# Will this change to a Trainium2 kernel pass its check?

The kernel runs 3 model parts in a row (stable3, qwenmoe, mobilellm) on the 8 cores of one Trainium2 chip. It is written with Tile and Bass and kept as a source tree under src/, which a build step joins into one file. The check builds it, runs it in the instruction-level simulator with the race detector on, and compares the outputs with a reference. The source before the change passes.

## The change

~~~diff
--- a/src/common/arena.py
+++ b/src/common/arena.py
@@ -3,13 +3,13 @@
 from src.common.kit import BF16, F32
 FIXED = {
     "tab32": ([128, WIDTH], F32), "tab16": ([128, WIDTH], BF16), "place": ([128, 4, 96], BF16), "minus_half": ([128, 12], F32),
-    "gain2": ([128, 16], F32), "gates": ([128, 4, 96], F32), "ga": ([128, 2], F32), "gm": ([128, 2], F32), "turn": ([128, 128], BF16),
+    "gain2": ([128, 16], F32), "gates": ([128, 4, 96], F32), "ga": ([128, 2], F32), "gm": ([128, 2], F32), "turn": ([128, 2, 2, 64], BF16),
     "stat": ([128, 64], F32),
     "x_all": ([96, 2560], BF16), "hid1": ([128, 7, 96], BF16), "y0": ([128, 512], BF16), "hid2": ([128, 12, 96], BF16),
     "y0_0": ([96, 512], BF16), "y0_1": ([96, 512], BF16), "y0_2": ([96, 512], BF16), "y0_3": ([96, 512], BF16), "part_o": ([96, 512], BF16),
     "got2": ([96, 896], BF16), "gots": ([96, 4, 144], BF16), "y1r": ([48, 2, 144], BF16), "got_o": ([96, 512], BF16), "y1b": ([64, 448], BF16), "y0r": ([32, 512], BF16),
     "qkv_tail": ([16, 1920], BF16), "xt": ([128, 2, 48], BF16), "xm": ([128, 2, 48], F32), "xg": ([128, 2, 48], BF16), "sq3": ([128, 2, 48], F32),
-    "p": ([128, 193], F32), "pb": ([128, 193], BF16), "pt": ([96, 2, 128], BF16), "dg": ([128, 120], BF16), "pn": ([6, 120], BF16),
+    "p": ([128, 194], F32), "pb": ([128, 4, 2, 48], BF16), "pt": ([96, 4, 128], BF16), "dg": ([128, 120], BF16), "pn": ([6, 120], BF16),
     "mt": ([64, 18, 6], BF16), "x2": ([128, 2, 48], F32), "sq4": ([128, 2, 48], F32),
     "pay": ([128, 2, 48], BF16), "ss_row": ([1, 48], F32), "rdiag": ([48, 48], F32), "r4": ([128, 48], F32), "gate4": ([128, 144], F32), "up4": ([128, 144], F32),
     "silu4": ([128, 144], F32), "hid4": ([128, 3, 48], BF16), "y2": ([48, 144], BF16),
@@ -20,7 +20,7 @@
 ZONES = {
     "low": {
         "z1": (0, [96, 2560], BF16), "ht1": (5120, [128, 20, 96], BF16), "silu1": (8960, [128, 672], F32), "part1": (11648, [96, 2048], BF16),
-        "kt": (0, [128, 18, 194], BF16), "sparse": (7008, [128, 18 * 38], BF16), "pq": (11840, [112, 962], BF16),
+        "kt": (0, [128, 36, 97], BF16), "even": (7008, [128, 36 * 32], BF16), "odd": (9312, [128, 36 * 32], BF16), "pq": (11840, [112, 962], BF16),
     },
     "high": {
         "turn_parts": (1408, [128, 2, 128], F32), "place32": (4480, [128, 4, 96], F32),
--- a/src/common/consts.py
+++ b/src/common/consts.py
@@ -1,5 +1,5 @@
 import numpy as np
-MAIN = {"ident": 128, "fold12": 32, "own6": 6}
+MAIN = {"ident": 128, "fold12": 32, "own6": 6, "parity": 2}
 SMALL = {"fold6": 32, "rows18": 128}
 MADE = {"ones": 128, "eighth": 96, "twice48": 48}
 AT, WIDTH = {}, 0
@@ -16,6 +16,7 @@
         "ident": p == q,
         "fold12": (p // 48 * 6 + p % 6 == q) & (p < 96),
         "own6": scored(p, q),
+        "parity": p % 32 // 3 % 2 == q,
         "fold6": p % 6 == q % 32,
         "rows18": scored(q, p % 6),
     }
--- a/src/common/vectors.py
+++ b/src/common/vectors.py
@@ -22,7 +22,7 @@
     nc, mem, pool = kit.nc, kit.mem, kit.lines["pool"]
     for ap in (kit.c32["ones"], kit.c16["ones"]):
         pool.inc(nc.gpsimd.memset(ap, 1.0))
-    for name in ("ga", "gm"):
+    for name in ("ga", "gm", "turn"):
         pool.inc(nc.gpsimd.memset(mem[name][:], 0.0))
     pool.wait(nc.gpsimd, pool.inc(nc.gpsimd.memset(mem["place32"][:], 0.0)))
     core = nc.gpsimd.partition_id()
@@ -60,7 +60,10 @@
             nc.vector.tensor_copy(out=mem[("ga", "gm")[c // 2]][:n, c % 2:c % 2 + 1], in_=bank[TURN][:n, 64 + c:65 + c])
         nc.vector.tensor_copy(out=mem["gain2"][:].rearrange("p (c j) -> p c j", j=4), in_=bank[TURN][:, 80:96].rearrange("p (j c) -> p c j", j=4))
         dve.wait(nc.vector, made)
-        dve.inc(nc.vector.tensor_tensor(out=mem["turn"][:], in0=parts[:, 0], in1=parts[:, 1], op=ALU.add))
+        for g in range(2):
+            own = slice(64 * g, 64 * g + 64)
+            twice = [parts[own, k, own].rearrange("p (o f) -> p o f", o=1).broadcast_to([64, 2, 64]) for k in range(2)]
+            dve.inc(nc.vector.tensor_tensor(out=mem["turn"][own, g], in0=twice[0], in1=twice[1], op=ALU.add))
         pe.wait(nc.scalar, third)
         act.inc(nc.scalar.copy(out=mem["gates"][:, 0:3, :].rearrange("p e t -> p (e t)"), in_=bank[GATES][:, 0:288]))
         lines["place"].wait(nc.scalar, lines["place"].total)
--- a/src/mobilellm/attend.py
+++ b/src/mobilellm/attend.py
@@ -1,30 +1,30 @@
 from src.common.evacuate import deal, ends
 from src.common.lines import section
 from src.mobilellm import queries, softmax
-from src.mobilellm.config import E, FLIP, MIX, PAIRS, PN, ROT, SCORES, SEQ, SS, V, row_of
+from src.mobilellm.config import E, FLIPS, MIX, PN, ROT, SCORES, SEQ, SLOTS, SS, V, row_of
 def mix(kit, shown):
     nc, mem, stream = kit.nc, kit.mem, kit.stream
     v = stream.wait(nc.tensor, "mo_v0")
-    shown[0][0].wait(nc.tensor, shown[0][1])
     ps = mem.bank[MIX]
-    for i in range(PAIRS):
-        for g in range(2):
-            for s in range(2):
-                nc.tensor.matmul(ps[64 * g:64 * g + 64, 3 * i:3 * i + 3], lhsT=v[:, 2 * i + g, E * s:E * s + E],
-                                 rhs=mem["pt"][:, s, row_of(i) + 3 * g:row_of(i) + 3 * g + 3], start=i == 0 and s == 0, stop=False,
-                                 skip_group_check=True, tile_position=(0, 64 * g))
-    shown[1][0].wait(nc.tensor, shown[1][1])
-    pn = mem["pn"][:, 0:108].rearrange("c (b g h) -> c g b h", b=SEQ, g=6)
-    cols = ps[:, 0:54].rearrange("p (b m h) -> p m b h", b=SEQ, m=3)
+    for x in range(SLOTS):
+        if x % 2 == 0:
+            shown[x // 2][0].wait(nc.tensor, shown[x // 2][1])
+        for c, m, d in ((c, m, d) for c in range(3) for m in range(3) for d in range(2)):
+            i, at = 3 * (2 * c + d) + m, 18 * c + 6 * m
+            nc.tensor.matmul(ps[64 * d:64 * d + 64, at:at + 6], lhsT=v[:, i, E * x:E * x + E], rhs=mem["pt"][:, x, row_of(i):row_of(i) + 6],
+                             start=x == at == 0, stop=False, skip_group_check=True, tile_position=(0, 64 * d))
+    shown[2][0].wait(nc.tensor, shown[2][1])
+    pn = mem["pn"][:, 0:108].rearrange("q (c d n h) -> q d n c h", c=3, d=2, n=6)
+    cols = ps[:, 0:54].rearrange("p (c n h) -> p n c h", c=3, n=6)
     for n in range(6):
-        m, g = divmod(n, 2)
-        mm = nc.tensor.matmul(cols[64 * g:64 * g + 64, m], lhsT=mem["v_new"][:SEQ, E * n:E * n + E], rhs=pn[:, n], start=False, stop=n >= 4,
-                              skip_group_check=True, tile_position=(0, 64 * g))
+        for d in range(2):
+            mm = nc.tensor.matmul(cols[64 * d:64 * d + 64, n], lhsT=mem["v_new"][:SEQ, E * n:E * n + E], rhs=pn[:, d, n], start=False, stop=n == 5,
+                                  skip_group_check=True, tile_position=(0, 64 * d))
     stream.free(mm, "mo_v0")
-    cols = ps[:, 0:54].rearrange("p (b m h) -> p m h b", b=SEQ, m=3)
-    heads = mem["mt"][:].rearrange("p (m g h) b -> p m g h b", m=3, g=2)
+    cols = ps[:, 0:54].rearrange("p (c k) -> p k c", c=3)
+    heads = mem["mt"][:].rearrange("p k (c d) -> p d k c", c=3)
     done = (kit.lines["freed"], stream.count_of("mo_v0"))
-    return deal(kit, [(*done, heads[:, :, g], cols[64 * g:64 * g + 64]) for g in range(2)])
+    return deal(kit, [(*done, heads[:, d], cols[64 * d:64 * d + 64]) for d in range(2)])
 def run(kit):
     mem = kit.mem
     with section(kit, "mo_attend") as sec:
@@ -33,8 +33,8 @@
         queries.values(kit, tokens_rooted)
         kit.fill.take(5)
         shown = softmax.turn(kit, *softmax.probabilities(kit, scored, rooted))
-        names = ("gq", "stat", "v_new", "qt", "turn", "sparse", "kt", "p", "pb", "pt", "dg", "pn", "mt", "tab16", "tab32", "minus_half")
+        names = ("gq", "stat", "v_new", "qt", "turn", "even", "odd", "kt", "p", "pb", "pt", "dg", "pn", "mt", "tab16", "tab32", "minus_half")
         mixed = mix(kit, shown)
         kit.fill.ends(sec)
-        ends(sec, mixed, *(mem[t] for t in names), *(mem.bank[b] for b in {V, SS, FLIP, ROT, SCORES, MIX, PN}))
+        ends(sec, mixed, *(mem[t] for t in names), *(mem.bank[b] for b in {V, SS, *FLIPS, ROT, SCORES, MIX, PN}))
 
--- a/src/mobilellm/config.py
+++ b/src/mobilellm/config.py
@@ -4,7 +4,8 @@
 HEADS_ALL = GROUPS * HEADS
 PAIRS = SEQ * GROUPS // 2
 BAND = 5
-PITCH = 38
+PITCH = 32
+SLOTS = 4
 KEYS = 193
 NEW = 96
 TILES = 9
@@ -21,6 +22,7 @@
 KEY_FLIP = ((0, 1), (3, 4))
 KEY_PARTS = (10, 8)
 V, SS, FLIP, ROT, SCORES, MIX, PN = 1, 2, 4, 7, 0, 2, 1
+FLIPS = (4, 3)
 def both(ap):
     return ap[:, 0:128].rearrange("p (i t) -> p i t", i=2)[:, :, 0:48]
 def loads_project(ins):
@@ -32,12 +34,12 @@
         at += width
     return out
 def loads_past(ins, name):
-    src, out, first = ins[f"mobilellm_{name}_past"].rearrange("b g (p h) e -> p (b g) (h e)", h=2), [], 0
+    src, out, first = ins[f"mobilellm_{name}_past"][:, :, :, :].flatten().rearrange("(i p f) -> p i f", p=96, f=SLOTS * E), [], 0
     for n, pairs in enumerate(KEY_PARTS if name == "k" else (PAIRS,)):
-        step, rows = (pairs, 2 * pairs) if name == "k" else (pairs // 2, 2 * pairs)
-        out.append(Load(f"mo_{name}{n}", [96, rows, 128], lambda t, first=first, step=step, rows=rows:
-                        [(t[:, i:i + step], src[:, first + i:first + i + step]) for i in range(0, rows, step)]))
-        first += rows
+        step = pairs // 2
+        out.append(Load(f"mo_{name}{n}", [96, pairs, SLOTS * E], lambda t, first=first, step=step, pairs=pairs:
+                        [(t[:, i:i + step], src[:, first + i:first + i + step]) for i in range(0, pairs, step)]))
+        first += pairs
     return out
 def loads_out(ins):
     src = ins["mobilellm_w_o"].rearrange("(k p) n -> p k n", p=E)
--- a/src/mobilellm/keys.py
+++ b/src/mobilellm/keys.py
@@ -12,18 +12,17 @@
             m = min(BANK, count - first)
             ps = mem.bank[KEY_FLIP[part][n]][:].bitcast(BF16)
             for i in range(first, first + m):
-                for half in range(2):
-                    at = 192 * (i - first) + 96 * half
-                    for g in range(2):
-                        op = nc.tensor.transpose(ps[64 * g:64 * g + 64, at:at + 96], raw[:, 2 * i + g, E * half:E * half + E],
-                                                 kit.c16["ident"][:96, 0:96], tile_position=(0, 64 * g))
+                for t in range(2):
+                    at = 192 * (i - first) + 96 * t
+                    op = nc.tensor.transpose(ps[:, at:at + 96], raw[:, i, 2 * E * t:2 * E * t + 2 * E], kit.c16["ident"][:96, 0:96])
             if first + m == count:
                 stream.free(op, load)
                 done = (kit.lines["freed"], stream.count_of(load))
             else:
                 done = (pe, pe.inc(op))
-            src = ps[:, 0:192 * m].rearrange("p (i h s) -> p i h s", i=m, h=2)
-            dst = mem["kt"][:, begin + first:begin + first + m, 0:2 * (NEW + 1)].rearrange("p i (h s) -> p i h s", h=2)[:, :, :, 0:NEW]
-            shown += deal(kit, [(*done, dst, src)], ("dve", "act")[n])
+            src = ps[:, 0:192 * m].rearrange("p (i t g s) -> p g i t s", i=m, t=2, g=2)
+            at = slice(begin + first, begin + first + m)
+            dst = mem["kt"][:].rearrange("p (i g) c -> p g i c", g=2)[:, :, at, 0:NEW].rearrange("p g i (t s) -> p g i t s", t=2)
+            shown += deal(kit, [(*done, dst[:, g], src[:, g]) for g in range(2)], ("dve", "act")[n])
         ends(sec, shown, mem["kt"], mem["tab16"], *(mem.bank[b] for b in KEY_FLIP[part]))
 
--- a/src/mobilellm/queries.py
+++ b/src/mobilellm/queries.py
@@ -36,16 +36,20 @@
 def rotate(kit, turned):
     nc, mem, pe, dve = kit.nc, kit.mem, kit.lines["pe"], kit.lines["dve"]
     dve.wait(nc.tensor, turned)
-    rotated = pe.inc(nc.tensor.matmul(mem.bank[ROT][:, 0:72], lhsT=mem["turn"][:], rhs=mem["qt"][:].rearrange("p j c b -> p (j c b)"),
-                                      start=True, stop=True))
+    for g in range(2):
+        mm = nc.tensor.matmul(mem.bank[ROT][:, 72 * g:72 * g + 72], lhsT=mem["turn"][:, g].rearrange("p d e -> p (d e)"),
+                              rhs=mem["qt"][:].rearrange("p j c b -> p (j c b)"), start=True, stop=True)
+    rotated = pe.inc(mm)
     summed = sums(kit)
-    rot = mem.bank[ROT][:, 0:72].rearrange("p (j c b) -> p j c b", j=3, c=4)
+    rot = mem.bank[ROT][:, 0:144].rearrange("p (g m c b) -> p g m c b", g=2, m=3, c=4)
     shown = []
-    for g, name in enumerate(("dve", "act")):
-        rows = slice(64 * g, 64 * g + 64)
-        sparse = mem["sparse"][rows].rearrange("p (b m w) -> p b m w", b=SEQ, m=3)[:, :, :, 3 * g:3 * g + 3]
-        new = mem["kt"][rows].rearrange("p (b m) s -> p b m s", b=SEQ)[:, :, :, NEW]
-        shown += deal(kit, [(pe, rotated, sparse, rot[rows, :, 0:3, :].rearrange("p h m b -> p b m h")),
-                            (pe, rotated, new, rot[rows, :, 3, :].rearrange("p m b -> p b m"))], name)
+    for half, (name, buffer) in enumerate((("dve", "even"), ("act", "odd"))):
+        rows = slice(64 * half, 64 * half + 64)
+        sparse = mem[buffer][rows].rearrange("p (b m g w) -> p g b m w", b=SEQ, m=3, g=2)
+        jobs = [(pe, rotated, sparse[:, g, :, :, 0:3], rot[rows, g, :, 0:3, :].rearrange("p m h b -> p b m h")) for g in range(2)]
+        if half == 0:
+            new = mem["kt"][rows].rearrange("p (b m g) s -> p g b m s", b=SEQ, m=3)[:, :, :, :, NEW]
+            jobs.append((pe, rotated, new, rot[rows, :, :, 3, :].rearrange("p g m b -> p g b m")))
+        shown += deal(kit, jobs, name)
     return shown, *scales(kit, summed)
 
--- a/src/mobilellm/softmax.py
+++ b/src/mobilellm/softmax.py
@@ -1,16 +1,18 @@
 from src.common.evacuate import deal
 from src.common.flip import flip
 from src.common.kit import ACT, ALU, AX
-from src.mobilellm.config import BAND, FLIP, KEYS, NEW, PAIRS, PITCH, PN, ROT, SCORES, SEQ
+from src.mobilellm.config import BAND, FLIPS, KEYS, NEW, PAIRS, PITCH, PN, SCORES, SEQ
 def scores(kit, ready):
     nc, mem = kit.nc, kit.mem
     for line, count in ready:
         line.wait(nc.tensor, count)
-    for r in range(BAND):
+    halves = (("even", 0, NEW + 1), ("odd", NEW + 1, NEW))
+    for r, g, half in ((r, g, half) for r in range(BAND) for g in range(2) for half in halves):
         for i in range(r, PAIRS, BAND):
-            a, first = i // BAND, PITCH * i - 6 * r
-            mm = nc.tensor.matmul(mem.bank[SCORES][32 * a:32 * a + 32, 0:KEYS], lhsT=mem["sparse"][:, first:first + 32], rhs=mem["kt"][:, i, 0:KEYS],
-                                  start=r == 0, stop=i + BAND >= PAIRS or r == BAND - 1, skip_group_check=True, tile_position=(0, 32 * a))
+            a, first, (name, at, width) = i // BAND, PITCH * (2 * i + g) - 6 * r - 3 * g, half
+            mm = nc.tensor.matmul(mem.bank[SCORES][32 * a:32 * a + 32, at:at + width], lhsT=mem[name][:, first:first + 32],
+                                  rhs=mem["kt"][:, 2 * i + g, 0:width], start=r == g == at, stop=g == 1 and (i + BAND >= PAIRS or r == BAND - 1),
+                                  skip_group_check=True, tile_position=(0, 32 * a))
     return kit.lines["pe"].inc(mm)
 def compact(ap):
     return ap.rearrange("p (a w) -> p a w", a=4)[:, :, 0:6 * BAND]
@@ -24,24 +26,32 @@
     dve.wait(nc.vector, dve.inc(nc.vector.reduce_max(out=st[:, 49:50], in_=sc[:, 0:KEYS], axis=AX.X)))
     low = dve.inc(nc.vector.tensor_scalar(out=st[:, 50:51], in0=st[:, 49:50], scalar1=st[:, 48:49], scalar2=-1.0, op0=ALU.mult, op1=ALU.mult))
     dve.wait(nc.scalar, low)
-    raised = act.inc(nc.scalar.activation(out=p[:], in_=sc[:, 0:KEYS], func=ACT.Exp, bias=st[:, 50:51], scale=st[:, 48:49],
+    raised = act.inc(nc.scalar.activation(out=p[:, 0:KEYS], in_=sc[:, 0:KEYS], func=ACT.Exp, bias=st[:, 50:51], scale=st[:, 48:49],
                                           accum_out=st[:, 51:52]))
     act.wait(nc.vector, raised)
     dve.wait(nc.vector, dve.inc(nc.vector.reciprocal(out=st[:, 52:53], in_=st[:, 51:52])))
-    scaled = dve.inc(nc.vector.tensor_scalar(out=mem["pb"][:], in0=p[:], scalar1=st[:, 52:53], scalar2=None, op0=ALU.mult))
+    shares = dve.inc(nc.vector.tensor_scalar(out=st[:, 53:55], in0=kit.c32["parity"], scalar1=st[:, 52:53], scalar2=None, op0=ALU.mult))
+    past = p[:].rearrange("p (s w) -> p s w", s=2)[:, :, 0:NEW].rearrange("p s (t q) -> p t s q", t=2)
+    own = mem["pb"][:].rearrange("p (t s) g q -> p g t s q", t=2)
+    dve.wait(nc.vector, shares)
+    dve.wait(nc.scalar, shares)
+    scaled = [(dve, dve.inc(nc.vector.tensor_scalar(out=own[:, 0], in0=past, scalar1=st[:, 53:54], scalar2=None, op0=ALU.mult))),
+              (act, act.inc(nc.scalar.activation(out=own[:, 1], in_=past, func=ACT.Copy, scale=st[:, 54:55])))]
     diag = dve.inc(nc.vector.tensor_scalar(out=mem["dg"][:].rearrange("p (a w) -> p a w", a=4), in0=compact(kit.c16["ident"]), scalar1=p[:, NEW:NEW + 1], scalar2=st[:, 52:53],
                                            op0=ALU.mult, op1=ALU.mult))
     return scaled, diag
 def turn(kit, scaled, diag):
     nc, mem, pe, dve = kit.nc, kit.mem, kit.lines["pe"], kit.lines["dve"]
-    dve.wait(nc.tensor, scaled)
-    op, ps = flip(kit, FLIP, [mem["pb"][:, (NEW + 1) * s:(NEW + 1) * s + 96] for s in range(2)], 128)
-    flipped = pe.inc(op)
+    for line, count in scaled:
+        line.wait(nc.tensor, count)
+    jobs = []
+    for n, b in enumerate(FLIPS):
+        op, ps = flip(kit, b, [mem["pb"][:, x].rearrange("p g q -> p (g q)") for x in (2 * n, 2 * n + 1)], 128)
+        jobs.append((pe, pe.inc(op), mem["pt"][:, 2 * n:2 * n + 2], ps[:96, 0:256].rearrange("p (s r) -> p s r", s=2)))
     dve.wait(nc.tensor, diag)
     spread = pe.inc(nc.tensor.matmul(mem.bank[PN][:SEQ, 0:120], lhsT=kit.c16["own6"], rhs=mem["dg"][:], start=True, stop=True))
     kit.fill.take(1)
-    shown = deal(kit, [(pe, flipped, mem["pt"][:], ps[:96, 0:256].rearrange("p (s r) -> p s r", s=2)),
-                       (pe, spread, mem["pn"][:], mem.bank[PN][:SEQ, 0:120])])
+    shown = deal(kit, [*jobs, (pe, spread, mem["pn"][:], mem.bank[PN][:SEQ, 0:120])])
     nc.scalar.preload_act_table(ACT.Silu)
     return shown
 
--- a/src/qwenmoe/layer.py
+++ b/src/qwenmoe/layer.py
@@ -2,12 +2,14 @@
 from src.common.evacuate import ends
 from src.common.lines import section
 from src.common.warm import warm
+from src.mobilellm.config import NEW
 from src.qwenmoe import down, experts, scale, tokens
 from src.qwenmoe.config import DOWN_A, DOWN_B, EXPERTS, ROWS, UP
 def run(kit, upto):
     nc, mem, lines, dve = kit.nc, kit.mem, kit.lines, kit.lines["dve"]
     with section(kit, "qwenmoe") as sec:
-        sec.ends(lines["pool"], lines["pool"].inc(nc.gpsimd.memset(mem["sparse"][:], 0.0)), mem["sparse"])
+        for name, ap in (("even", mem["even"][:]), ("odd", mem["odd"][:]), ("kt", mem["kt"][:, :, NEW])):
+            sec.ends(lines["pool"], lines["pool"].inc(nc.gpsimd.memset(ap, 0.0)), mem[name])
         kit.stream.issue(upto)
         down.seed_a(kit, 0)
         warm(kit, DOWN_B[1], 28)
--- a/src/stable3/layer.py
+++ b/src/stable3/layer.py
@@ -37,6 +37,6 @@
         for name in ("rows", "gates_in", "qkv_tail"):
             sec.ends(lines["small"], lines["small"].total, mem[name])
         sec.ends(lines["place"], lines["place"].total, mem["place32"])
-        for name in ("tab16", "tab32", "place32", "ga", "gm"):
+        for name in ("tab16", "tab32", "place32", "ga", "gm", "turn"):
             sec.ends(pool, pool.total, mem[name])
 
~~~

## Review

The diff rewrites rotate in src/mobilellm/queries.py so that two matmuls write columns 0 to 143 of bank ROT, where one wrote columns 0 to 71. Which other writers and readers use bank ROT in this file, at which columns, and what orders them?

~~~text
$ cat -n src/mobilellm/queries.py | sed -n '1,60p'
1	from src.common.evacuate import deal
2	from src.common.kit import ACT, ALU, F32
3	from src.common.rms import inv_root
4	from src.mobilellm.config import FLIP, NEW, PQ_AT, ROT, SEQ, SS, SUMS, V
5	def add(kit):
6	    nc, mem, pe = kit.nc, kit.mem, kit.lines["pe"]
7	    gq, sel, ps = mem["gq"], kit.c16["fold6"][:48, 0:SEQ], mem.bank[FLIP]
8	    nc.scalar.preload_act_table(ACT.Exp)
9	    for j in range(3):
10	        for c, at in enumerate(PQ_AT[:4]):
11	            n = 4 * j + c
12	            mm = nc.tensor.matmul(ps[:, SEQ * n:SEQ * n + SEQ], lhsT=gq[:, at + 128 * j:at + 128 * j + 128], rhs=sel, start=n == 0, stop=True, skip_group_check=True)
13	    [(_, turned)] = deal(kit, [(pe, pe.inc(mm), mem["qt"][:].rearrange("p j c b -> p (j c b)"), ps[:, 0:12 * SEQ])])
14	    return turned
15	def sums(kit):
16	    mem, squares = kit.mem, kit.mem["gq"][:, SUMS:SUMS + 2].bitcast(F32)
17	    kit.nc.tensor.matmul(mem.bank[SS][:, 1:2], lhsT=kit.c32["rows18"][:48, :], rhs=squares, start=True, stop=True)
18	    return kit.lines["pe"].inc(kit.nc.tensor.matmul(mem.bank[SS][:32, 0:1], lhsT=kit.c32["fold6"][:48, 0:32], rhs=squares, start=False, stop=True,
19	                                                    skip_group_check=True))
20	def values(kit, rooted):
21	    nc, mem, pe = kit.nc, kit.mem, kit.lines["pe"]
22	    for i, at in enumerate(PQ_AT[4:]):
23	        mm = nc.tensor.matmul(mem.bank[V][0:32, 192 * i:192 * i + 192], lhsT=kit.c16["fold6"][:48, 0:32], rhs=mem["gq"][:, at:at + 192],
24	                              start=i == 0, stop=True, skip_group_check=True)
25	    pe.wait(nc.scalar, pe.inc(mm))
26	    kit.lines["pool"].wait(nc.scalar, rooted)
27	    kit.lines["act"].inc(nc.scalar.activation(out=mem["v_new"][:], in_=mem.bank[V][0:32, 0:384], func=ACT.Copy, scale=mem["stat"][0:32, 46:47]))
28	def scales(kit, summed):
29	    nc, mem, st, dve, pool = kit.nc, kit.mem, kit.mem["stat"], kit.lines["dve"], kit.lines["pool"]
30	    kit.lines["pe"].wait(nc.vector, summed)
31	    for i, n in enumerate((1, 64)):
32	        var = dve.inc(nc.vector.tensor_scalar(out=st[:, 44 + i:45 + i], in0=mem.bank[SS][:, 1:2], scalar1=n / 1152, scalar2=n * 1e-6, op0=ALU.mult, op1=ALU.add))
33	    dve.wait(nc.gpsimd, var)
34	    rows = pool.inc(nc.gpsimd.tensor_tensor(out=st[:, 47:49], in0=st[:, 44:46], in1=mem["minus_half"][:, 0:2], op=ALU.pow))
35	    return rows, inv_root(kit, st[:32, 46:47], mem.bank[SS][:32, 0:1], st[:32, 43:44], 1152)
36	def rotate(kit, turned):
37	    nc, mem, pe, dve = kit.nc, kit.mem, kit.lines["pe"], kit.lines["dve"]
38	    dve.wait(nc.tensor, turned)
39	    rotated = pe.inc(nc.tensor.matmul(mem.bank[ROT][:, 0:72], lhsT=mem["turn"][:], rhs=mem["qt"][:].rearrange("p j c b -> p (j c b)"),
40	                                      start=True, stop=True))
41	    summed = sums(kit)
42	    rot = mem.bank[ROT][:, 0:72].rearrange("p (j c b) -> p j c b", j=3, c=4)
43	    shown = []
44	    for g, name in enumerate(("dve", "act")):
45	        rows = slice(64 * g, 64 * g + 64)
46	        sparse = mem["sparse"][rows].rearrange("p (b m w) -> p b m w", b=SEQ, m=3)[:, :, :, 3 * g:3 * g + 3]
47	        new = mem["kt"][rows].rearrange("p (b m) s -> p b m s", b=SEQ)[:, :, :, NEW]
48	        shown += deal(kit, [(pe, rotated, sparse, rot[rows, :, 0:3, :].rearrange("p h m b -> p b m h")),
49	                            (pe, rotated, new, rot[rows, :, 3, :].rearrange("p m b -> p b m"))], name)
50	    return shown, *scales(kit, summed)
~~~

Lines 36 to 49 show that bank ROT is written and read in rotate; old line 48 takes column axis j as h and c as m, whereas the diff takes j as m and c as h. Lines 5 to 13 leave qt as (j c b). From PQ_AT on line 10: which axis is head and which is group pair?

~~~text
$ cat -n src/mobilellm/config.py | sed -n '1,60p'
1	from src.common.stream import Load
2	D, MINE = 1152, 144
3	SEQ, GROUPS, HEADS, E = 6, 6, 3, 64
4	HEADS_ALL = GROUPS * HEADS
5	PAIRS = SEQ * GROUPS // 2
6	BAND = 5
7	PITCH = 38
8	KEYS = 193
9	NEW = 96
10	TILES = 9
11	def row_of(i):
12	    return 32 * (i // BAND) + 6 * (i % BAND)
13	HID = 3
14	ROWS_MINE = [(0, 128), (128, 16)]
15	PROJECT = (0, 1, 2)
16	UPPER = 64
17	SUMS = 960
18	LOWER = 962
19	PQ_AT = (0, LOWER, 384, LOWER + 384, 768, LOWER + 768)
20	XT, SQ = 3, 3
21	KEY_FLIP = ((0, 1), (3, 4))
22	KEY_PARTS = (10, 8)
23	V, SS, FLIP, ROT, SCORES, MIX, PN = 1, 2, 4, 7, 0, 2, 1
24	def both(ap):
25	    return ap[:, 0:128].rearrange("p (i t) -> p i t", i=2)[:, :, 0:48]
26	def loads_project(ins):
27	    return [Load("mo_qkv", [128, 1920], lambda t: pieces_project(ins, t, 0))]
28	def pieces_project(ins, t, i):
29	    (first, rows), out, at = ROWS_MINE[i], [], 0
30	    for name, width in (("q", D), ("k", 384), ("v", 384)):
31	        out.append((t[:rows, at:at + width], ins[f"mobilellm_w_{name}"][first:first + rows, :]))
32	        at += width
33	    return out
34	def loads_past(ins, name):
35	    src, out, first = ins[f"mobilellm_{name}_past"].rearrange("b g (p h) e -> p (b g) (h e)", h=2), [], 0
36	    for n, pairs in enumerate(KEY_PARTS if name == "k" else (PAIRS,)):
37	        step, rows = (pairs, 2 * pairs) if name == "k" else (pairs // 2, 2 * pairs)
38	        out.append(Load(f"mo_{name}{n}", [96, rows, 128], lambda t, first=first, step=step, rows=rows:
39	                        [(t[:, i:i + step], src[:, first + i:first + i + step]) for i in range(0, rows, step)]))
40	        first += rows
41	    return out
42	def loads_out(ins):
43	    src = ins["mobilellm_w_o"].rearrange("(k p) n -> p k n", p=E)
44	    return [Load("mo_o", [E, 2 * TILES, MINE], lambda t: [(t[:], src)])]
45	def loads_mlp(ins):
46	    out = []
47	    for name in ("gate", "up"):
48	        w = ins[f"mobilellm_w_{name}"].rearrange("(r f) n -> r f n", f=MINE)
49	        main, rest = w[:, 0:128].rearrange("r p n -> p r n"), w[:, 128:MINE]
50	        out.append(Load(f"mo_{name}", [128, TILES, 384], lambda t, main=main, rest=rest: [(t[:, 0:8, :], main), (t[:, 8, :], rest)]))
51	    wd = ins["mobilellm_w_down"].rearrange("(k p) n -> p k n", p=128)
52	    return out + [Load("mo_down", [128, HID, D], lambda t: [(t[:], wd)])]
~~~

The same question runs on from PQ_AT in queries.py line 10: which lines of src/ write or name gq, PQ_AT, pq and SUMS, and so fix the column order that qt inherits?

~~~text
$ grep -rnE '"gq"|PQ_AT|"pq"|"pq_|mo_q|w_q|SUMS' src
src/mobilellm/queries.py:4:from src.mobilellm.config import FLIP, NEW, PQ_AT, ROT, SEQ, SS, SUMS, V
src/mobilellm/queries.py:7:    gq, sel, ps = mem["gq"], kit.c16["fold6"][:48, 0:SEQ], mem.bank[FLIP]
src/mobilellm/queries.py:10:        for c, at in enumerate(PQ_AT[:4]):
src/mobilellm/queries.py:16:    mem, squares = kit.mem, kit.mem["gq"][:, SUMS:SUMS + 2].bitcast(F32)
src/mobilellm/queries.py:22:    for i, at in enumerate(PQ_AT[4:]):
src/mobilellm/queries.py:23:        mm = nc.tensor.matmul(mem.bank[V][0:32, 192 * i:192 * i + 192], lhsT=kit.c16["fold6"][:48, 0:32], rhs=mem["gq"][:, at:at + 192],
src/mobilellm/config.py:17:SUMS = 960
src/mobilellm/config.py:19:PQ_AT = (0, LOWER, 384, LOWER + 384, 768, LOWER + 768)
src/mobilellm/config.py:27:    return [Load("mo_qkv", [128, 1920], lambda t: pieces_project(ins, t, 0))]
src/mobilellm/project.py:5:from src.mobilellm.config import D, PROJECT, ROWS_MINE, SQ, SUMS, UPPER, XT, both
src/mobilellm/project.py:27:    w = [stream.wait(nc.tensor, "mo_qkv"), mem["qkv_tail"]]
src/mobilellm/project.py:40:        done.append((pe, pe.inc(mm)) if c < 2 else (kit.lines["freed"], stream.count_of("mo_qkv")))
src/mobilellm/project.py:41:    stream.free(mm, "mo_qkv")
src/mobilellm/project.py:48:    pq = mem["pq"]
src/mobilellm/project.py:53:        shown = deal(kit, [*jobs[:2], jobs[2], (*sums, pq[:48, SUMS:SUMS + 2].bitcast(F32), mem.bank[SQ][:48, 0:1])])
src/mobilellm/project.py:57:        ends(sec, shown, *(mem[t] for t in ("gotf", "xg", "sq3", "pq", "ga", "qkv_tail", "tab16", "tab32")),
src/mobilellm/attend.py:36:        names = ("gq", "stat", "v_new", "qt", "turn", "sparse", "kt", "p", "pb", "pt", "dg", "pn", "mt", "tab16", "tab32", "minus_half")
src/schedule.py:26:    return first + ["qw_down_a0", "qw_down_a1", "qw_down_a2", "qw_down_a3", "qw_down_a3t", "mo_qkv", "mo_k0", "mo_k1", "qw_down_b0", "mo_v0",
src/schedule.py:54:    x.at("qkv parts").sequences_to_owners(mem["gq"], mem["pq"])
src/common/arena.py:16:    "gotf": ([96, 4, 144], BF16), "gq": ([48, 1922], BF16), "mt_all": ([64, 8, 108], BF16), "ss_all": ([8, 48], F32), "h4a": ([128, 8, 48], BF16),
src/common/arena.py:23:        "kt": (0, [128, 18, 194], BF16), "sparse": (7008, [128, 18 * 38], BF16), "pq": (11840, [112, 962], BF16),
src/common/exchange.py:8:    "y0 parts": ("got1",), "y0": ("y0_0", "y0_1", "y0_2", "y0_3"), "y1 parts": ("gotf",), "qkv parts": ("gq",), "second parts": ("gots",), "mix": ("mt_all",),
src/common/shards.py:16:    "mobilellm_w_q": (ALL8, None),
~~~

PQ_AT in config.py line 19 gives column bases 0, 962, 384, 1346, 768 and 1730, yet the lines do not say which heads lie there. From the grep, project.py 27 to 53 fills pq: which columns of mo_qkv go to which column and row range of pq?

~~~text
$ cat -n src/mobilellm/project.py | sed -n '1,60p'
1	from src.common.evacuate import deal, ends
2	from src.common.kit import ALU, F32
3	from src.common.lines import section
4	from src.common.products import along
5	from src.mobilellm.config import D, PROJECT, ROWS_MINE, SQ, SUMS, UPPER, XT, both
6	def added(kit):
7	    mem, mm = kit.mem, None
8	    for i, (first, rows) in enumerate(ROWS_MINE):
9	        for r in range(4):
10	            mm = kit.nc.tensor.matmul(mem.bank[XT][:rows, 64 * i:64 * i + 48], lhsT=mem["gotf"][:, r, first:first + rows],
11	                                      rhs=kit.c16["twice48"][:96, :], start=r == 0, stop=r == 3)
12	    return mm
13	def features(kit):
14	    nc, mem, pe, dve = kit.nc, kit.mem, kit.lines["pe"], kit.lines["dve"]
15	    xg, sq, xt = mem["xg"], mem["sq3"], mem["xt"]
16	    sums = both(mem.bank[XT])
17	    pe.wait(nc.vector, pe.inc(added(kit)))
18	    gain = mem["ga"][:].rearrange("p (i o) -> p i o", o=1).broadcast_to([128, 2, 48])
19	    scaled = dve.inc(nc.vector.tensor_tensor(out=xg[:], in0=sums, in1=gain, op=ALU.mult))
20	    dve.wait(nc.vector, dve.inc(nc.vector.tensor_copy(out=xt[:], in_=sums)))
21	    return scaled, dve.inc(nc.vector.tensor_tensor(out=sq[:], in0=xt[:], in1=xt[:], op=ALU.mult))
22	def residual(kit):
23	    gain = kit.mem["gm"][:].rearrange("p (i o) -> p i o", o=1).broadcast_to([128, 2, 48])
24	    kit.lines["dve"].inc(kit.nc.vector.tensor_tensor(out=kit.mem["xm"][:], in0=kit.mem["xt"][:], in1=gain, op=ALU.mult))
25	def products(kit, scaled, squared):
26	    nc, mem, pe, dve, stream = kit.nc, kit.mem, kit.lines["pe"], kit.lines["dve"], kit.stream
27	    w = [stream.wait(nc.tensor, "mo_qkv"), mem["qkv_tail"]]
28	    dve.wait(nc.tensor, scaled)
29	    done = []
30	    for c, b in enumerate(PROJECT):
31	        for i, (first, rows) in enumerate(ROWS_MINE):
32	            width = 384 if c < 2 else 192
33	            for g in range(2):
34	                at = 768 * c + width * g
35	                rhs = w[i][:rows, at:at + width]
36	                if at < D:
37	                    rhs = rhs.rearrange("p (g h e) -> p h g e", g=2, h=3)
38	                mm = nc.tensor.matmul(mem.bank[b][UPPER * g:UPPER * g + 48, 0:width], lhsT=mem["xg"][:rows, i, :], rhs=rhs, start=i == 0, stop=i == 1,
39	                                      skip_group_check=True, tile_position=(0, UPPER * g))
40	        done.append((pe, pe.inc(mm)) if c < 2 else (kit.lines["freed"], stream.count_of("mo_qkv")))
41	    stream.free(mm, "mo_qkv")
42	    dve.wait(nc.tensor, squared)
43	    for i, (first, rows) in enumerate(ROWS_MINE):
44	        mms = along(kit, [mem.bank[SQ][:48, 0:1]], mem["sq3"][:rows, i, :], [kit.c32["ones"][:rows, 0:1]], i == 0, i == 1)
45	    return done, (pe, pe.inc(mms[-1]))
46	def run(kit, upto):
47	    mem = kit.mem
48	    pq = mem["pq"]
49	    with section(kit, "mo_project") as sec:
50	        scaled, squared = features(kit)
51	        done, sums = products(kit, scaled, squared)
52	        jobs = [(*at, pq[:, 384 * c:384 * c + width], mem.bank[b][:112, 0:width]) for c, (at, b, width) in enumerate(zip(done, PROJECT, (384, 384, 192)))]
53	        shown = deal(kit, [*jobs[:2], jobs[2], (*sums, pq[:48, SUMS:SUMS + 2].bitcast(F32), mem.bank[SQ][:48, 0:1])])
54	        kit.stream.issue(upto, hold=shown)
55	        residual(kit)
56	        sec.ends(kit.lines["dve"], kit.lines["dve"].total, mem["xm"], mem["xt"], mem["gm"])
57	        ends(sec, shown, *(mem[t] for t in ("gotf", "xg", "sq3", "pq", "ga", "qkv_tail", "tab16", "tab32")),
58	             *(mem.bank[b] for b in (*PROJECT, XT)))
~~~

The grep showed w_q in src/common/shards.py line 16 with no column order beside it. Does the reference define the order of query heads, groups and rotation for mobilellm, and how does it use the past keys and values?

~~~text
$ grep -rnE 'mobilellm|reshape|einsum|rot|groups|transpose|repeat' reference.py
8:kernel_name = 'stack_stable3_qwenmoe_mobilellm'
24:    return {'stable3_x': _draw(ks[0], (96, 2560), 1.0, 0.0), 'stable3_g_m': _draw(ks[1], (2560,), 0.1, 1.0), 'stable3_b_m': _draw(ks[2], (2560,), 0.1, 0.0), 'stable3_w_gate': _draw(ks[3], (2560, 6912), 0.019764, 0.0), 'stable3_w_up': _draw(ks[4], (2560, 6912), 0.019764, 0.0), 'stable3_w_down': _draw(ks[5], (6912, 25
33:def _turn_mobilellm(v, cos, sin):
49:    hid = jax.nn.silu(jnp.einsum('td,xdf->xtf', h, w_gate)) * jnp.einsum('td,xdf->xtf', h, w_up)
50:    y = jnp.einsum('tx,xtd->td', gates, jnp.einsum('xtf,xfd->xtd', hid, w_down))
56:def _mobilellm(x, g_a, w_q, w_k, w_v, k_past, v_past, w_o, g_m, w_gate, w_up, w_down, cos, sin):
59:    q = (h @ w_q).reshape(48, 6, 3, 64)
60:    k = (h @ w_k).reshape(48, 6, 64)
61:    val = (h @ w_v).reshape(48, 6, 64)
62:    q = _turn_mobilellm(q, cos[:, None, None, :], sin[:, None, None, :])
63:    k = _turn_mobilellm(k, cos[:, None, :], sin[:, None, :])
66:    s = jnp.einsum('bkge,bkse->bkgs', q, keys) * 0.125
67:    mix = jnp.einsum('bkgs,bkse->bkge', jax.nn.softmax(s, axis=-1), vals).reshape(48, 1152)
76:def reference(stable3_x, stable3_g_m, stable3_b_m, stable3_w_gate, stable3_w_up, stable3_w_down, qwenmoe_g_m, qwenmoe_w_gate, qwenmoe_w_up, qwenmoe_w_down, qwenmoe_w_sg, qwenmoe_w_su, qwenmoe_w_sd, qwenmoe_gates, mobilellm_g_a, mobilellm_w_q, mobilellm_w_k, mobilellm_w_v, mobilellm_k_past, mobilellm_v_past, mobilell
79:    y2 = _mobilellm(y1[:48, :1152], mobilellm_g_a, mobilellm_w_q, mobilellm_w_k, mobilellm_w_v, mobilellm_k_past, mobilellm_v_past, mobilellm_w_o, mobilellm_g_m, mobilellm_w_gate, mobilellm_w_up, mobilellm_w_down, mobilellm_cos, mobilellm_sin)
~~~

The same question has a second side in src/common/shards.py line 16, where mobilellm_w_q has ALL8. Do the lines there permute the columns of w_q, w_k, w_v, w_o or the past tensors before the kernel sees them?

~~~text
$ cat -n src/common/shards.py | sed -n '1,60p'
1	ALL8 = ("core_a", "core_b", "hbm")
2	PAIRS = ("core_a", "core_b")
3	HALF = "hbm"
4	SHARDS = {
5	    "stable3_w_gate": (None, ALL8),
6	    "stable3_w_up": (None, ALL8),
7	    "stable3_w_down": (ALL8, None),
8	    "qwenmoe_w_gate": (PAIRS, None, HALF),
9	    "qwenmoe_w_up": (PAIRS, None, HALF),
10	    "qwenmoe_w_down": (PAIRS, HALF, None),
11	    "qwenmoe_w_sg": (None, ALL8),
12	    "qwenmoe_w_su": (None, ALL8),
13	    "qwenmoe_w_sd": (ALL8, None),
14	    "qwenmoe_gates": (None, PAIRS),
15	    "mobilellm_g_a": (ALL8,),
16	    "mobilellm_w_q": (ALL8, None),
17	    "mobilellm_w_k": (ALL8, None),
18	    "mobilellm_w_v": (ALL8, None),
19	    "mobilellm_k_past": (ALL8, None, None, None),
20	    "mobilellm_v_past": (ALL8, None, None, None),
21	    "mobilellm_w_o": (None, ALL8),
22	    "mobilellm_g_m": (ALL8,),
23	    "mobilellm_w_gate": (None, ALL8),
24	    "mobilellm_w_up": (None, ALL8),
25	    "mobilellm_w_down": (ALL8, None),
26	}
~~~

project.py lines 34 to 38 reorder each 384 query columns to (h g e), so for c below 3 j in qt is the head and c the group pair, likely against the diff's reading of axis j as m. shards.py permutes nothing. Memory is next: where do the enlarged tiles lie, and do even, odd, kt or pb meet a neighbour?

~~~text
$ cat -n src/common/arena.py | sed -n '1,75p'
1	from contextlib import ExitStack
2	from src.common.consts import WIDTH
3	from src.common.kit import BF16, F32
4	FIXED = {
5	    "tab32": ([128, WIDTH], F32), "tab16": ([128, WIDTH], BF16), "place": ([128, 4, 96], BF16), "minus_half": ([128, 12], F32),
6	    "gain2": ([128, 16], F32), "gates": ([128, 4, 96], F32), "ga": ([128, 2], F32), "gm": ([128, 2], F32), "turn": ([128, 128], BF16),
7	    "stat": ([128, 64], F32),
8	    "x_all": ([96, 2560], BF16), "hid1": ([128, 7, 96], BF16), "y0": ([128, 512], BF16), "hid2": ([128, 12, 96], BF16),
9	    "y0_0": ([96, 512], BF16), "y0_1": ([96, 512], BF16), "y0_2": ([96, 512], BF16), "y0_3": ([96, 512], BF16), "part_o": ([96, 512], BF16),
10	    "got2": ([96, 896], BF16), "gots": ([96, 4, 144], BF16), "y1r": ([48, 2, 144], BF16), "got_o": ([96, 512], BF16), "y1b": ([64, 448], BF16), "y0r": ([32, 512], BF16),
11	    "qkv_tail": ([16, 1920], BF16), "xt": ([128, 2, 48], BF16), "xm": ([128, 2, 48], F32), "xg": ([128, 2, 48], BF16), "sq3": ([128, 2, 48], F32),
12	    "p": ([128, 193], F32), "pb": ([128, 193], BF16), "pt": ([96, 2, 128], BF16), "dg": ([128, 120], BF16), "pn": ([6, 120], BF16),
13	    "mt": ([64, 18, 6], BF16), "x2": ([128, 2, 48], F32), "sq4": ([128, 2, 48], F32),
14	    "pay": ([128, 2, 48], BF16), "ss_row": ([1, 48], F32), "rdiag": ([48, 48], F32), "r4": ([128, 48], F32), "gate4": ([128, 144], F32), "up4": ([128, 144], F32),
15	    "silu4": ([128, 144], F32), "hid4": ([128, 3, 48], BF16), "y2": ([48, 144], BF16),
16	    "gotf": ([96, 4, 144], BF16), "gq": ([48, 1922], BF16), "mt_all": ([64, 8, 108], BF16), "ss_all": ([8, 48], F32), "h4a": ([128, 8, 48], BF16),
17	    "h4b": ([128, 48], BF16), "got4": ([96, 4, 144], BF16),
18	    "out0b": ([96, 512], BF16), "out1": ([96, 1152], BF16), "out1b": ([96, 896], BF16), "out2": ([48, 1152], BF16),
19	}
20	ZONES = {
21	    "low": {
22	        "z1": (0, [96, 2560], BF16), "ht1": (5120, [128, 20, 96], BF16), "silu1": (8960, [128, 672], F32), "part1": (11648, [96, 2048], BF16),
23	        "kt": (0, [128, 18, 194], BF16), "sparse": (7008, [128, 18 * 38], BF16), "pq": (11840, [112, 962], BF16),
24	    },
25	    "high": {
26	        "turn_parts": (1408, [128, 2, 128], F32), "place32": (4480, [128, 4, 96], F32),
27	        "silu2": (0, [128, 2, 288], F32), "tmp2": (2304, [128, 288], F32), "gs2": (3456, [128, 288], F32), "rdiag2": (4608, [96, 96], F32),
28	    },
29	    "rows": {
30	        "vec_in": (0, [10, 512], BF16), "rows": (2560, [4, 864], BF16), "gates_in": (4288, [96, 3], BF16), "vec1f": (4320, [128, 2, 20], F32),
31	        "v_new": (768, [32, 384], BF16), "qt": (1536, [128, 3, 4, 6], BF16),
32	    },
33	    "parts": {
34	        "got1": (0, [96, 2048], BF16), "sq2": (0, [96, 2048], BF16),
35	        "part_a0": (0, [112, 576], BF16), "part_a1": (1152, [112, 576], BF16), "part_b": (2304, [96, 896], BF16),
36	    },
37	    "tokens": {"ht2": (0, [128, 16, 96], BF16), "part4": (768, [112, 576], BF16)},
38	}
39	RING = 118 * 1024
40	def size_of(shape, dtype):
41	    n = 4 if dtype == F32 else 2
42	    for d in shape[1:]:
43	        n *= d
44	    return -(-n // 32) * 32
45	class Arena:
46	    def __init__(self, nc):
47	        self.nc, self.stack, self.t = nc, ExitStack(), {}
48	        self.start = -(-nc.sbuf_base // 32) * 32
49	        at = 0
50	        for name, (shape, dtype) in FIXED.items():
51	            self.put(name, shape, dtype, at)
52	            at += size_of(shape, dtype)
53	        for uses in ZONES.values():
54	            for name, (offset, shape, dtype) in uses.items():
55	                self.put(name, shape, dtype, at + offset)
56	            at += max(offset + size_of(shape, dtype) for offset, shape, dtype in uses.values())
57	        self.ring_at = at
58	        self.total = at + RING
59	        self.fence = self.stack.enter_context(nc.sbuf_tensor("arena", [128, self.total // 2], BF16))
60	        self.bank = [self.stack.enter_context(nc.psum_tensor(f"bank{i}", [128, 512], F32)) for i in range(8)]
61	    def put(self, name, shape, dtype, at):
62	        self.t[name] = self.nc.alloc_sbuf_tensor_at(name, shape, dtype, offset=self.start + at)
63	        return self.t[name]
64	    def __getitem__(self, name):
65	        return self.t[name]
~~~

The diff adds turn to the pool memsets and writes its two diagonal quarters on the vector engine. Do the lines in vectors.py order the memset before those writes, and does turn keep zeros elsewhere?

~~~text
$ cat -n src/common/vectors.py | sed -n '14,80p'
14	        (rows[0:1, 656:800], ins["mobilellm_g_m"].rearrange("(o f) -> o f", o=1)),
15	        (rows[0:1, 800:832], ins["mobilellm_cos"][:, :]),
16	        (rows[0:1, 832:864], ins["mobilellm_sin"][:, :]),
17	        (mem["gates_in"][:], ins["qwenmoe_gates"][:, :]),
18	        *pieces_project(ins, mem["qkv_tail"], 1),
19	    ):
20	        small.inc(nc.scalar.dma_start(out=dst, in_=src), 16)
21	def made(kit):
22	    nc, mem, pool = kit.nc, kit.mem, kit.lines["pool"]
23	    for ap in (kit.c32["ones"], kit.c16["ones"]):
24	        pool.inc(nc.gpsimd.memset(ap, 1.0))
25	    for name in ("ga", "gm"):
26	        pool.inc(nc.gpsimd.memset(mem[name][:], 0.0))
27	    pool.wait(nc.gpsimd, pool.inc(nc.gpsimd.memset(mem["place32"][:], 0.0)))
28	    core = nc.gpsimd.partition_id()
29	    for n in range(4):
30	        op = nc.gpsimd.dma_start(out=mem["place32"][32 * n:32 * n + 12, n, :], in_=kit.tables[2][:, ds(42 - core * 6, 96)])
31	        kit.lines["place"].inc(op, 16)
32	def spread(kit):
33	    nc, mem, lines = kit.nc, kit.mem, kit.lines
34	    pe, act, dve, pool = (lines[n] for n in ("pe", "act", "dve", "pool"))
35	    rows, c16, c32, bank = mem["rows"], kit.c16, kit.c32, mem.bank
36	    with section(kit, "vectors") as sec:
37	        lines["small"].wait(nc.tensor, lines["small"].total)
38	        for j in range(4):
39	            nc.tensor.matmul(bank[TURN][:, 80 + 4 * j:84 + 4 * j], lhsT=rows[0:4, j:512:4], rhs=c16["ident"][0:4, 0:4], start=True, stop=True)
40	        one = c16["ident"][0:1, 0:1]
41	        for c, (at, n) in enumerate(GAINS):
42	            nc.tensor.matmul(bank[TURN][:n, 64 + c:65 + c], lhsT=rows[0:1, 512 + at:512 + at + n], rhs=one, start=True, stop=True)
43	        second = pe.inc(nc.tensor.matmul(bank[TURN][:, 0:64], lhsT=c16["ones"][0:1, :], rhs=rows[0:1, 800:864], start=True, stop=True))
44	        for e in range(3):
45	            mm = nc.tensor.matmul(bank[GATES][:, 96 * e:96 * e + 96], lhsT=mem["gates_in"][:, e:e + 1].broadcast_to([96, 128]),
46	                                  rhs=c16["ident"][:96, 0:96], start=True, stop=True)
47	        third = pe.inc(mm)
48	        pe.wait(nc.vector, second)
49	        parts, ident = mem["turn_parts"], kit.c32["ident"]
50	        cos, sin = (bank[TURN][:, 32 * k:32 * k + 32].rearrange("p (o f) -> p o f", o=1) for k in range(2))
51	        nc.vector.tensor_tensor(out=parts[:, 0].rearrange("p (n f) -> p n f", n=4), in0=ident.rearrange("p (n f) -> p n f", n=4),
52	                                in1=cos.broadcast_to([128, 4, 32]), op=ALU.mult)
53	        views = [t.rearrange("p (a h f) -> p h a f", a=2, h=2) for t in (parts[:, 1], ident)]
54	        for h, sign in ((0, -1.0), (1, 1.0)):
55	            made = nc.vector.scalar_tensor_tensor(out=views[0][:, h], in0=views[1][:, 1 - h], scalar=sign, in1=sin.broadcast_to([128, 2, 32]),
56	                                                  op0=ALU.mult, op1=ALU.mult)
57	        nc.vector.tensor_tensor(out=c16["twice48"][:96, :], in0=c16["ident"][:96, 0:48], in1=c16["ident"][:96, 48:96], op=ALU.add)
58	        made = dve.inc(made)
59	        for c, (at, n) in enumerate(GAINS):
60	            nc.vector.tensor_copy(out=mem[("ga", "gm")[c // 2]][:n, c % 2:c % 2 + 1], in_=bank[TURN][:n, 64 + c:65 + c])
61	        nc.vector.tensor_copy(out=mem["gain2"][:].rearrange("p (c j) -> p c j", j=4), in_=bank[TURN][:, 80:96].rearrange("p (j c) -> p c j", j=4))
62	        dve.wait(nc.vector, made)
63	        dve.inc(nc.vector.tensor_tensor(out=mem["turn"][:], in0=parts[:, 0], in1=parts[:, 1], op=ALU.add))
64	        pe.wait(nc.scalar, third)
65	        act.inc(nc.scalar.copy(out=mem["gates"][:, 0:3, :].rearrange("p e t -> p (e t)"), in_=bank[GATES][:, 0:288]))
66	        lines["place"].wait(nc.scalar, lines["place"].total)
67	        act.inc(nc.scalar.copy(out=mem["place"][:], in_=mem["place32"][:]))
68	        for line in (act, dve):
69	            for name in ("rows", "gates_in", "gain2", "turn", "turn_parts", "ga", "gm", "gates", "place", "place32", "tab16", "tab32"):
70	                sec.ends(line, line.total, mem[name])
71	            for b in (TURN, GATES):
72	                sec.ends(line, line.total, bank[b])
~~~

The diff adds a table named parity of width 2, read by softmax through c32. How do the lines in consts.py lay out MAIN, and does parity reach the float table with columns of its own?

~~~text
$ cat -n src/common/consts.py | sed -n '1,60p'
1	import numpy as np
2	MAIN = {"ident": 128, "fold12": 32, "own6": 6}
3	SMALL = {"fold6": 32, "rows18": 128}
4	MADE = {"ones": 128, "eighth": 96, "twice48": 48}
5	AT, WIDTH = {}, 0
6	for _name, _w in (MAIN | SMALL | MADE).items():
7	    AT[_name] = (WIDTH, _w)
8	    WIDTH += _w
9	MAIN_W, SMALL_W = sum(MAIN.values()), sum(SMALL.values())
10	PLACE = 138
11	def scored(row, sequence):
12	    return ((row // 32 * 5 + row % 32 // 6) // 3 == sequence) & (row % 32 < 30)
13	def tables():
14	    p, q = np.arange(128)[:, None], np.arange(128)[None, :]
15	    t = {
16	        "ident": p == q,
17	        "fold12": (p // 48 * 6 + p % 6 == q) & (p < 96),
18	        "own6": scored(p, q),
19	        "fold6": p % 6 == q % 32,
20	        "rows18": scored(q, p % 6),
21	    }
22	    main = np.concatenate([t[n][:, :w] for n, w in MAIN.items()], axis=1)
23	    small = np.concatenate([t[n][:48, :w] for n, w in SMALL.items()], axis=1)
24	    r, c = np.arange(12)[:, None], np.arange(PLACE)[None, :]
25	    place = c == 42 + r // 6 * 48 + r % 6
26	    return [np.ascontiguousarray(a.astype(np.float32)) for a in (main, small, place)]
27	def embed(kit):
28	    kit.tables = [kit.nc.inline_tensor(t, name=f"table{i}") for i, t in enumerate(tables())]
29	    kit.c32 = {n: kit.mem["tab32"][:, a:a + w] for n, (a, w) in AT.items()}
30	    kit.c16 = {n: kit.mem["tab16"][:, a:a + w] for n, (a, w) in AT.items()}
~~~

Bank 3 becomes a second flip bank through FLIPS, while config.py line 20 gives XT and SQ bank 3 and line 21 gives it to KEY_FLIP. In attend.py, what precedes softmax.turn in the section, and what does ends hand back?

~~~text
$ cat -n src/mobilellm/attend.py | sed -n '1,42p'
1	from src.common.evacuate import deal, ends
2	from src.common.lines import section
3	from src.mobilellm import queries, softmax
4	from src.mobilellm.config import E, FLIP, MIX, PAIRS, PN, ROT, SCORES, SEQ, SS, V, row_of
5	def mix(kit, shown):
6	    nc, mem, stream = kit.nc, kit.mem, kit.stream
7	    v = stream.wait(nc.tensor, "mo_v0")
8	    shown[0][0].wait(nc.tensor, shown[0][1])
9	    ps = mem.bank[MIX]
10	    for i in range(PAIRS):
11	        for g in range(2):
12	            for s in range(2):
13	                nc.tensor.matmul(ps[64 * g:64 * g + 64, 3 * i:3 * i + 3], lhsT=v[:, 2 * i + g, E * s:E * s + E],
14	                                 rhs=mem["pt"][:, s, row_of(i) + 3 * g:row_of(i) + 3 * g + 3], start=i == 0 and s == 0, stop=False,
15	                                 skip_group_check=True, tile_position=(0, 64 * g))
16	    shown[1][0].wait(nc.tensor, shown[1][1])
17	    pn = mem["pn"][:, 0:108].rearrange("c (b g h) -> c g b h", b=SEQ, g=6)
18	    cols = ps[:, 0:54].rearrange("p (b m h) -> p m b h", b=SEQ, m=3)
19	    for n in range(6):
20	        m, g = divmod(n, 2)
21	        mm = nc.tensor.matmul(cols[64 * g:64 * g + 64, m], lhsT=mem["v_new"][:SEQ, E * n:E * n + E], rhs=pn[:, n], start=False, stop=n >= 4,
22	                              skip_group_check=True, tile_position=(0, 64 * g))
23	    stream.free(mm, "mo_v0")
24	    cols = ps[:, 0:54].rearrange("p (b m h) -> p m h b", b=SEQ, m=3)
25	    heads = mem["mt"][:].rearrange("p (m g h) b -> p m g h b", m=3, g=2)
26	    done = (kit.lines["freed"], stream.count_of("mo_v0"))
27	    return deal(kit, [(*done, heads[:, :, g], cols[64 * g:64 * g + 64]) for g in range(2)])
28	def run(kit):
29	    mem = kit.mem
30	    with section(kit, "mo_attend") as sec:
31	        ready, rooted, tokens_rooted = queries.rotate(kit, queries.add(kit))
32	        scored = softmax.scores(kit, ready)
33	        queries.values(kit, tokens_rooted)
34	        kit.fill.take(5)
35	        shown = softmax.turn(kit, *softmax.probabilities(kit, scored, rooted))
36	        names = ("gq", "stat", "v_new", "qt", "turn", "sparse", "kt", "p", "pb", "pt", "dg", "pn", "mt", "tab16", "tab32", "minus_half")
37	        mixed = mix(kit, shown)
38	        kit.fill.ends(sec)
39	        ends(sec, mixed, *(mem[t] for t in names), *(mem.bank[b] for b in {V, SS, FLIP, ROT, SCORES, MIX, PN}))
~~~

Bank 3 and the tiles kt, even, odd and turn must be ordered across sections. Which lines in src/ define section, ends and deal, and do they wait for the earlier users of a tile or leave that to Tile?

~~~text
$ grep -rnE 'def (section|ends|deal|flip)|\.wait_for|tile_release|bank\[3\]|mem\["(turn|mt|sparse|kt)"\]' src
src/qwenmoe/layer.py:10:        sec.ends(lines["pool"], lines["pool"].inc(nc.gpsimd.memset(mem["sparse"][:], 0.0)), mem["sparse"])
src/qwenmoe/fill.py:58:    def ends(self, sec):
src/mobilellm/queries.py:39:    rotated = pe.inc(nc.tensor.matmul(mem.bank[ROT][:, 0:72], lhsT=mem["turn"][:], rhs=mem["qt"][:].rearrange("p j c b -> p (j c b)"),
src/mobilellm/queries.py:46:        sparse = mem["sparse"][rows].rearrange("p (b m w) -> p b m w", b=SEQ, m=3)[:, :, :, 3 * g:3 * g + 3]
src/mobilellm/queries.py:47:        new = mem["kt"][rows].rearrange("p (b m) s -> p b m s", b=SEQ)[:, :, :, NEW]
src/mobilellm/attend.py:25:    heads = mem["mt"][:].rearrange("p (m g h) b -> p m g h b", m=3, g=2)
src/mobilellm/softmax.py:12:            mm = nc.tensor.matmul(mem.bank[SCORES][32 * a:32 * a + 32, 0:KEYS], lhsT=mem["sparse"][:, first:first + 32], rhs=mem["kt"][:, i, 0:KEYS],
src/mobilellm/keys.py:26:            dst = mem["kt"][:, begin + first:begin + first + m, 0:2 * (NEW + 1)].rearrange("p i (h s) -> p i h s", h=2)[:, :, :, 0:NEW]
src/mobilellm/keys.py:28:        ends(sec, shown, mem["kt"], mem["tab16"], *(mem.bank[b] for b in KEY_FLIP[part]))
src/schedule.py:59:    x.at("mix").slots_to_all(mem["mt_all"], mem["mt"])
src/common/flip.py:2:def flip(kit, bank, views, width, pitch=None):
src/common/evacuate.py:1:def deal(kit, jobs, order="dve act"):
src/common/evacuate.py:11:def ends(sec, shown, *tensors):
src/common/lines.py:17:    def ends(self, line, count, *tensors):
src/common/lines.py:20:def section(kit, name):
src/common/stream.py:73:    def ends(self, sec):
src/common/vectors.py:63:        dve.inc(nc.vector.tensor_tensor(out=mem["turn"][:], in0=parts[:, 0], in1=parts[:, 1], op=ALU.add))
~~~

attend.py lines 34 and 38 run kit.fill inside the section in which bank 3 becomes a flip bank; the diff's arena.py has kt, even and odd end below pq at 11840. Which banks do the fill and the down projection of qwenmoe accumulate in, and is bank 3 among them?

~~~text
$ grep -rnE 'DOWN_A|DOWN_B|bank\[|^[A-Z0-9_, ]+ = ' src/qwenmoe
src/qwenmoe/down.py:3:from src.qwenmoe.config import B, DOWN_A, DOWN_B, EXPERTS, HID
src/qwenmoe/down.py:12:    mem, banks = kit.mem, DOWN_A[half]
src/qwenmoe/down.py:26:            mm = beside(kit, spot(kit, DOWN_A[half], b, g), g, mem["hid2"][:HID[m], 3 * e + m, 48 * half:48 * half + 48], rows, False, stop)
src/qwenmoe/down.py:42:    for bank, (first, width) in zip(DOWN_B, B):
src/qwenmoe/down.py:44:            [mm] = along(kit, [kit.mem.bank[bank][:96, at:at + wide]], kit.mem["place"][:, n, :], [kit.mem["y0"][:, src:src + wide]], False, False)
src/qwenmoe/tokens.py:4:PAIR, AHEAD = 2, 3
src/qwenmoe/experts.py:5:PARTS = ((128, 0, 192), (96, 192, 288))
src/qwenmoe/experts.py:11:        spots = [Spot(mem.bank[bank], rows, 96 * m) for m, rows in enumerate(HID)]
src/qwenmoe/experts.py:26:    g, u = mem.bank[GATE[e % 2]], mem.bank[UP[e % 2]]
src/qwenmoe/config.py:2:D, F = 2048, 352
src/qwenmoe/config.py:3:EXPERTS = 4
src/qwenmoe/config.py:4:J = 4
src/qwenmoe/config.py:5:TILES = 16
src/qwenmoe/config.py:6:SHORT = 12
src/qwenmoe/config.py:7:CHUNKS = TILES // J
src/qwenmoe/config.py:8:HID = [128, 128, 96]
src/qwenmoe/config.py:9:FOLD = (0, 1)
src/qwenmoe/config.py:10:TURNS = (2, 3, 6, 7)
src/qwenmoe/config.py:11:SCALE = 7
src/qwenmoe/config.py:12:GATE, UP = (0, 2), (1, 3)
src/qwenmoe/config.py:13:HALVES = 2
src/qwenmoe/config.py:14:STEP = CHUNKS // HALVES
src/qwenmoe/config.py:15:A = 1152
src/qwenmoe/config.py:16:B = [(1152, 448), (1600, 448)]
src/qwenmoe/config.py:17:DOWN_A, DOWN_B = ((4, 5), (6, 7)), (5, 6)
src/qwenmoe/config.py:18:ROWS = ("y0_0", "y0_1", "y0_2", "y0_3")
src/qwenmoe/layer.py:6:from src.qwenmoe.config import DOWN_A, DOWN_B, EXPERTS, ROWS, UP
src/qwenmoe/layer.py:13:        warm(kit, DOWN_B[1], 28)
src/qwenmoe/layer.py:27:        shown = halves.store(kit, DOWN_A[0], done, mem["part_a0"])
src/qwenmoe/layer.py:35:        shown = halves.store(kit, DOWN_A[1], done, mem["part_a1"])
src/qwenmoe/layer.py:36:        ends(sec, shown, mem["hid2"], mem["part_a1"], *(mem.bank[b] for b in DOWN_A[1]))
src/qwenmoe/head.py:11:            mm = fold(kit, mem.bank[b], kit.c16["fold12"][:96, :], parts, 256)
src/qwenmoe/head.py:12:            jobs.append((pe, pe.inc(mm), mem["y0"][:, 256 * half:256 * half + 256], mem.bank[b][:, 0:256]))
src/qwenmoe/head.py:13:        ends(sec, deal(kit, jobs), *(mem[t] for t in ("got1", "y0", "tab16")), *(mem.bank[b] for b in FOLD))
src/qwenmoe/scale.py:18:    mm = nc.tensor.matmul(mem.bank[SCALE][:, 0:96], lhsT=kit.c32["ones"][:96, :], rhs=mem["rdiag2"][:], start=True, stop=True)
src/qwenmoe/scale.py:19:    [(_, shown)] = deal(kit, [(pe, pe.inc(mm), mem["gates"][:, 3, :], mem.bank[SCALE][:, 0:96])])
src/qwenmoe/fill.py:5:from src.qwenmoe.config import A, B, DOWN_B, EXPERTS, HID
src/qwenmoe/fill.py:7:ORDER = ("qw_down_b0", "qw_down_b1", "qw_down_b2", "qw_down_b3", "st_rest")
src/qwenmoe/fill.py:11:        banks = [f"bank{b}" for b in DOWN_B]
src/qwenmoe/fill.py:27:        [mm] = along(kit, [kit.mem.bank[DOWN_B[i]][:96, 0:width]], kit.mem["hid2"][:HID[m], 3 * e + m, :],
(44 lines in all)
~~~

Line 27 of fill.py accumulates in DOWN_B, banks 5 and 6 (config.py line 17), not in bank 3; the banks of the st_rest steps are not shown. The section waits in lines.py stay unread. With the axes of qt settled by project.py line 37 and PQ_AT, does the check report wrong values?

## Verdict

1. The change splits past keys and values four slots to a partition, doubles the rotation per group g, and rewrites the views of queries, scores, softmax and mix.
2. Weighs most: the axes of qt. project.py lines 34-38 order each 384 query columns as (h g e). PQ_AT's first three entries are the bases of group pairs 0, 1, 2, and queries.py line 12 steps 128 columns per j. So for c below 3, j is the head and c the pair; for c=3 (keys), j is the pair. Old line 48 of queries.py says so: "p h m b". The new view says "p m h b", so j becomes the pair and c the head. Pair m, head h gets the query of pair h, head m. The turn matmul leaves columns unpermuted, and mix and mt keep the order (m g h), so nothing undoes the swap. Scores for m different from h are wrong.
3. Memory in low: kt needs 36*97*2 = 6984, under 7008; even 7008 + 2304 = 9312; odd 9312 + 2304 = 11616, under pq at 11840. These four do not overlap one another. Total SBUF was not checked; open.
4. Windows: a predecessor's block starts 32 columns earlier and holds three; the start is at most 27 columns back, so it stays out.
5. Bank 3: the product in fill.py line 27 uses 5 and 6; ends now names both flip banks. The waits in lines.py, and those behind the turn memset, were not read; open, lighter.

Forecast: wrong values.

## The check

~~~text
tile_stack_stable3_qwenmoe_mobilellm.py: 41 modules, 1526 lines
Relative error of output 0 in the simulator: 3.066e-03
Relative error of output 1 in the simulator: 4.715e-03
Relative error of output 2 in the simulator: 3.902e-01
E   AssertionError: relative error 3.902494e-01 > 2e-2 in output 2
E   assert 0.3902494368733502 < 0.02
1 failed
~~~

## Finding the cause

The run answered the question: output 2 alone fails, at 3.902e-01 against 2e-2, while outputs 0 and 1 pass and no race or bad read is reported. Does giving the query columns in rotate their head and pair axes in the old order bring output 2 under the limit?

The check names output 2, with relative error 3.902e-01 above 2e-2. In src/mobilellm/project.py, line 37 orders each 384 query columns as (h g e), and PQ_AT in config.py gives one base per group pair. queries.py lines 9 to 12 step j by 128 columns inside the base c, so for c below 3 axis j of qt is the head and axis c the pair. The changed line of rotate that builds the jobs reads rot[rows, g, :, 0:3, :] as "p m h b", which takes j for the pair and c for the head. The block of pair m and head h in even and odd thus receives the query of pair h and head m, and the scores with m different from h use a wrong query. The key column, c equal to 3, is rightly indexed by pair on j.

~~~diff
--- a/src/mobilellm/queries.py
+++ b/src/mobilellm/queries.py
@@ -46,7 +46,7 @@
     for half, (name, buffer) in enumerate((("dve", "even"), ("act", "odd"))):
         rows = slice(64 * half, 64 * half + 64)
         sparse = mem[buffer][rows].rearrange("p (b m g w) -> p g b m w", b=SEQ, m=3, g=2)
-        jobs = [(pe, rotated, sparse[:, g, :, :, 0:3], rot[rows, g, :, 0:3, :].rearrange("p m h b -> p b m h")) for g in range(2)]
+        jobs = [(pe, rotated, sparse[:, g, :, :, 0:3], rot[rows, g, :, 0:3, :].rearrange("p h m b -> p b m h")) for g in range(2)]
         if half == 0:
             new = mem["kt"][rows].rearrange("p (b m g) s -> p g b m s", b=SEQ, m=3)[:, :, :, :, NEW]
             jobs.append((pe, rotated, new, rot[rows, :, :, 3, :].rearrange("p g m b -> p g b m")))
~~~

The kernel likely passes: each head and pair gets its own query, so output 2 falls well below 2e-2, while outputs 0 and 1 stay at 3.066e-03 and 4.715e-03. The shapes and the waits do not change, so no new race is likely.

~~~text
tile_stack_stable3_qwenmoe_mobilellm.py: 41 modules, 1526 lines
Relative error of output 0 in the simulator: 3.066e-03
Relative error of output 1 in the simulator: 4.715e-03
Relative error of output 2 in the simulator: 6.187e-03
1 passed
~~~

## Why

In src/mobilellm/project.py, line 37 orders each 384 query columns as (h g e), and add in queries.py steps j by 128 columns inside base c. For c below 3, qt therefore holds the head on j and the group pair on c. The changed rotate read the query columns of bank ROT as "p m h b", so even and odd received, for pair m and head h, the query of pair h and head m. That run failed in output 2 alone, at 3.902e-01 against 2e-2. Restoring "p h m b" in that one line, with nothing else altered, gave 6.187e-03 and a pass. To carry away: the query view of ROT that took j as head and c as pair held, before the change and in the version that passed, and the view with the two names exchanged failed.

Read before the verdict: src/mobilellm/queries.py:1-60, src/mobilellm/config.py:1-60, src/mobilellm/project.py:1-60, src/common/shards.py:1-60, src/common/arena.py:1-75, src/common/vectors.py:14-80, src/common/consts.py:1-60, src/mobilellm/attend.py:1-42.
